# Will this change to a Trainium2 kernel pass its check?

The kernel runs 3 model parts in a row (stable3, qwenmoe, mobilellm) on the 8 cores of one Trainium2 chip. It is written with Tile and Bass and kept as a source tree under src/, which a build step joins into one file. The check builds it, runs it in the instruction-level simulator with the race detector on, and compares the outputs with a reference. The source before the change passes.

## The change

~~~diff
--- a/src/mobilellm/config.py
+++ b/src/mobilellm/config.py
@@ -36,5 +36,5 @@
         main, rest = w[:, 0:128].rearrange("r p n -> p r n"), w[:, 128:MINE]
         out.append(Load(f"mo_{name}", [128, TILES, 384], lambda t, main=main, rest=rest: [(t[:, 0:8, :], main), (t[:, 8, :], rest)]))
     wd = ins["mobilellm_w_down"].rearrange("(k p) n -> p k n", p=128)
-    return out + [Load("mo_down", [128, HID, D], lambda t: [(t[:], wd)])]
+    return out + [Load("mo_down", [128, HID, D], lambda t: [(t[..., a:a + 384], wd[..., a:a + 384]) for a in (0, 384, 768)])]
 
--- a/src/schedule.py
+++ b/src/schedule.py
@@ -17,7 +17,7 @@
 def loads(ins):
     b = qwenmoe_config.loads_down(ins, "b", qwenmoe_config.B)
     return (stable3_config.loads(ins) + qwenmoe_config.loads_in(ins) + qwenmoe_config.loads_down(ins, "a", qwenmoe_config.A)
-            + stable3_rest.loads(ins) + b[:1] + mobilellm_config.loads_project(ins) + mobilellm_config.loads_past(ins, "k")
+            + stable3_rest.loads(ins) + mobilellm_config.loads_project(ins) + mobilellm_config.loads_past(ins, "k") + b[:1]
             + mobilellm_config.loads_past(ins, "v") + b[1:3] + mobilellm_config.loads_out(ins) + b[3:] + mobilellm_config.loads_mlp(ins))
 def run(tc, ins, outs):
     kit = Kit(tc, ins, outs)
@@ -36,16 +36,16 @@
     vectors.spread(kit)
     head.run(kit)
     x.at("h2").slots_to_all(mem["ht2"], mem["h2t"], mem["ss2_all"], mem["ss2_row"])
-    qwenmoe.run(kit, "mo_k")
+    qwenmoe.run(kit, "qw_down_b0")
     x.at("y1 parts").features_to_owners(mem["gotf"], mem["part2"], MINE, hold=True)
     stable3_rest.run(kit)
-    qwenmoe.rest(kit, (0,))
     x.at("row parts").rows_to_owners((mem["got2"], mem["part2"], 0, 1152), (mem["got_o"], mem["part_o"], 0, 512))
 def third_layer(kit, mem, x):
     nc, outs = kit.nc, kit.outs
     project.run(kit, "mo_up")
     x.at("qkv parts").sequences_to_owners(mem["gq"], mem["pq"])
     keys.run(kit)
+    qwenmoe.rest(kit, (0,))
     attend.run(kit)
     x.at("mix").slots_to_all(mem["mt_all"], mem["mt"])
     qwenmoe.rest(kit, (1, 2))
--- a/src/stable3/config.py
+++ b/src/stable3/config.py
@@ -8,7 +8,7 @@
 VEC = 0
 DOWN = (4, 5, 6, 7)
 MAIN = 2048
-PER_LOAD = 2
+DOWN_LOADS = [(0, 1), (2, 3), (4,), (5,), (6,)]
 def loads(ins):
     out = []
     for c in range(CHUNKS):
@@ -16,9 +16,9 @@
             w = ins[f"stable3_w_{name}"].rearrange("(c p j) n -> c p (j n)", p=128, j=J)[c]
             out.append(Load(f"st_{name}{c}", [128, J * F], lambda t, w=w: [(t[:], w)]))
     wd = ins["stable3_w_down"]
-    for d in range(3):
-        src = wd[256 * d:256 * d + 256, 0:MAIN].rearrange("(k p) n -> p k n", p=128)
-        out.append(Load(f"st_down{d}", [128, PER_LOAD, MAIN], lambda t, src=src: [(t[:], src)]))
-    out.append(Load("st_down3", [96, 1, MAIN], lambda t: [(t[:, 0, :], wd[768:864, 0:MAIN])]))
+    for d, tiles in enumerate(DOWN_LOADS):
+        rows, first = HID[tiles[0]], 128 * tiles[0]
+        src = wd[first:first + rows * len(tiles), 0:MAIN].rearrange("(k p) n -> p k n", p=rows)
+        out.append(Load(f"st_down{d}", [rows, len(tiles), MAIN], lambda t, src=src: [(t[:], src)]))
     return out
 
--- a/src/stable3/down.py
+++ b/src/stable3/down.py
@@ -1,22 +1,20 @@
 from src.common.evacuate import deal
 from src.common.products import along
-from src.stable3.config import DOWN, HID
+from src.stable3.config import DOWN, DOWN_LOADS, HID
 def seed(kit):
     mem = kit.mem
     for n, b in enumerate(DOWN):
         along(kit, [mem.bank[b][:96, :]], kit.c16["eighth"][:96, 0:96], [mem["x_all"][:, 512 * n:512 * n + 512]], True, False)
 def matmuls(kit, hid_ready):
     nc, mem, pe, stream = kit.nc, kit.mem, kit.lines["pe"], kit.stream
-    for i in range(7):
-        load = f"st_down{i // 2}"
-        if i % 2 == 0:
-            w = stream.wait(nc.tensor, load)
-        kit.lines["dve"].wait(nc.tensor, hid_ready[i])
-        mms = along(kit, [mem.bank[b][:96, :] for b in DOWN], mem["hid1"][:HID[i], i, :],
-                    [w[:HID[i], i % 2, 512 * n:512 * n + 512] for n in range(4)], False, i == 6)
-        if i % 2 == 1 or i == 6:
-            stream.free(mms[-1], load)
-    return [(pe, pe.inc(mm)) for mm in mms[:3]] + [(kit.lines["freed"], stream.count_of("st_down3"))]
+    for d, tiles in enumerate(DOWN_LOADS):
+        w = stream.wait(nc.tensor, f"st_down{d}")
+        for k, i in enumerate(tiles):
+            kit.lines["dve"].wait(nc.tensor, hid_ready[i])
+            mms = along(kit, [mem.bank[b][:96, :] for b in DOWN], mem["hid1"][:HID[i], i, :],
+                        [w[:, k, 512 * n:512 * n + 512] for n in range(4)], False, i == 6)
+        stream.free(mms[-1], f"st_down{d}")
+    return [(pe, pe.inc(mm)) for mm in mms[:3]] + [(kit.lines["freed"], stream.count_of("st_down4"))]
 def store(kit, done):
     mem = kit.mem
     return deal(kit, [(line, count, mem["part1"][:, 512 * n:512 * n + 512], mem.bank[DOWN[n]][:96, :]) for n, (line, count) in enumerate(done)],
--- a/src/stable3/layer.py
+++ b/src/stable3/layer.py
@@ -12,7 +12,7 @@
             lines["vin"].inc(nc.scalar.dma_start(out=mem["vec_in"][5 * i:5 * i + 5, :], in_=src), 16)
         pool = lines["pool"]
         pool.wait(nc.gpsimd, pool.inc(nc.gpsimd.memset(mem["minus_half"][:], -0.5)))
-        kit.stream.issue("st_down3")
+        kit.stream.issue("st_down4")
         vectors.load(kit)
         std = norm.stats(kit)
         vectors.made(kit)
--- a/src/stable3/rest.py
+++ b/src/stable3/rest.py
@@ -2,6 +2,7 @@
 from src.common.lines import section
 from src.common.products import along
 from src.common.stream import Load
+from src.common.warm import warm
 from src.stable3.config import HID, MAIN
 BANK = 3
 def loads(ins):
@@ -18,5 +19,6 @@
             mms = along(kit, [ps], mem["hid1"][:HID[i], i, :], [w[:HID[i], i, :]], False, i == 6)
         stream.free(mms[-1], "st_rest")
         shown = deal(kit, [(freed, stream.count_of("st_rest"), mem["part_o"][:], ps)])
-        ends(sec, shown, mem["x_all"], mem["hid1"], mem["tab16"], mem["part_o"], mem.bank[BANK])
+        warm(kit, 0, 7)
+        ends(sec, shown, mem["x_all"], mem["hid1"], mem["tab16"], mem["gain2"], mem["part_o"], mem.bank[0], mem.bank[BANK])
 
~~~

## Review

The diff moves b[:1] in the load order, splits the st_down loads, and passes gain2 and bank 0 to ends. To find out: where are stream functions, the names st_down, qw_down_b0, gain2 and the function ends defined or used in src/?

~~~text
$ grep -rnE 'class Stream|class Load|def issue|def ends|def warm|ends\(|warm\(|st_down|down_b|gain2|stream\.issue|qwenmoe\.r' src
src/qwenmoe/layer.py:10:            sec.ends(lines["pool"], lines["pool"].inc(nc.gpsimd.memset(mem[name][:], 0.0)), mem[name])
src/qwenmoe/layer.py:11:        kit.stream.issue(upto)
src/qwenmoe/layer.py:24:        warm(kit, 7, 2)
src/qwenmoe/layer.py:25:        ends(sec, shown, *(mem[t] for t in ("ht2", "silu2", "tmp2", "hid2", "gates", "part2", "place", "y0", "gain2", "tab16",
src/qwenmoe/layer.py:38:        ends(sec, shown, *tensors)
src/qwenmoe/head.py:21:        gained = dve.inc(nc.vector.tensor_tensor(out=h[:], in0=y0[:], in1=mem["gain2"][:], op=ALU.mult))
src/qwenmoe/head.py:34:        ends(sec, shown, *(mem[t] for t in ("got1", "sq2", "stat", "y0", "h2", "h2t", "tab16", "tab32", "gain2", "ss2_row")),
src/stable3/down.py:11:        load = f"st_down{i // 2}"
src/stable3/down.py:19:    return [(pe, pe.inc(mm)) for mm in mms[:3]] + [(kit.lines["freed"], stream.count_of("st_down3"))]
src/stable3/config.py:21:        out.append(Load(f"st_down{d}", [128, PER_LOAD, MAIN], lambda t, src=src: [(t[:], src)]))
src/stable3/config.py:22:    out.append(Load("st_down3", [96, 1, MAIN], lambda t: [(t[:, 0, :], wd[768:864, 0:MAIN])]))
src/stable3/layer.py:15:        kit.stream.issue("st_down3")
src/stable3/layer.py:20:            sec.ends(pool, pool.inc(nc.gpsimd.memset(mem[name][:], 0.0)), mem[name])
src/stable3/layer.py:28:        kit.stream.issue(upto)
src/stable3/layer.py:31:                sec.ends(line, line.total, mem[name])
src/stable3/layer.py:33:                sec.ends(line, line.total, mem.bank[b])
src/stable3/layer.py:35:            sec.ends(lines["small"], lines["small"].total, mem[name])
src/stable3/layer.py:37:            sec.ends(pool, pool.total, mem[name])
src/stable3/layer.py:38:        sec.ends(lines["place"], lines["place"].total, mem["place32"])
src/stable3/rest.py:21:        ends(sec, shown, mem["x_all"], mem["hid1"], mem["tab16"], mem["part_o"], mem.bank[BANK])
src/mobilellm/mlp.py:56:        warm(kit, SPARE, 1)
src/mobilellm/mlp.py:59:        names = ("h4a", "h4b", "ss_all", "stat", "minus_half", "rdiag", "r4", "gate4", "up4", "silu4", "hid4", "part4", "gain2", "tab16", "tab32")
src/mobilellm/mlp.py:60:        ends(sec, shown, *(mem[t] for t in names), *(mem.bank[b] for b in (GATE, UP, SUM, SCALE, *DOWN)))
src/mobilellm/project.py:49:        stream.issue(upto, hold=(kit.lines["pe"], folded))
src/mobilellm/project.py:50:        warm(kit, SPARE, 3)
src/mobilellm/project.py:56:        ends(sec, shown, *(mem[t] for t in ("gotf", "xt", "xg", "sq3", "pq", "ga", "gain2", "tab16", "tab32")),
src/mobilellm/finish.py:16:            sec.ends(dve, done, mem[name])
src/mobilellm/finish.py:17:        sec.ends(dve, done, mem.bank[SUM])
src/mobilellm/attend.py:40:        names = ("gq", "stat", "qk", "v_new", "qt", "turn", "sparse", "kt", "p", "pb", "pt", "dg", "pn", "mt", "gain2", "tab16", "tab32", "minus_half")
src/mobilellm/attend.py:41:        ends(sec, mix(kit, shown), *(mem[t] for t in names), *(mem.bank[b] for b in {*QK, V, SS, FLIP, ROT, SCORES, MIX, PN}))
src/mobilellm/softmax.py:14:    warm(kit, ROT, 5)
src/mobilellm/out.py:17:                    stream.issue(upto, hold=(pe, pe.inc(mm)))
src/mobilellm/out.py:35:            sec.ends(dve, done, mem[name])
src/mobilellm/out.py:37:            sec.ends(dve, done, mem.bank[b])
src/mobilellm/keys.py:30:        ends(sec, shown, mem["kt"], mem["tab16"], *(mem.bank[b] for b in KEY_FLIP))
src/schedule.py:39:    qwenmoe.run(kit, "mo_k")
src/schedule.py:42:    qwenmoe.rest(kit, (0,))
src/schedule.py:51:    qwenmoe.rest(kit, (1, 2))
src/schedule.py:56:    qwenmoe.rest(kit, (3,))
src/common/evacuate.py:11:def ends(sec, shown, *tensors):
(57 lines in all)
~~~

The last result listed the callers: qwenmoe/layer.py, stable3/layer.py and the ends calls, with ends at common/evacuate.py:11. From stream.issue, stream.wait and count_of in the diff: where are the stream, Kit, warm and ordering helpers in src/common?

~~~text
$ grep -rnE '^(class|def|from|import)|    def |[A-Z_]+ = ' src/common
src/common/flip.py:1:from src.common.kit import BF16
src/common/flip.py:2:def flip(kit, bank, views, width, pitch=None):
src/common/evacuate.py:1:def deal(kit, jobs, order="dve act"):
src/common/evacuate.py:11:def ends(sec, shown, *tensors):
src/common/products.py:1:def across(kit, spots, weights, tokens, first, last):
src/common/products.py:6:class Spot:
src/common/products.py:7:    def __init__(self, bank, rows, at, width=96):
src/common/products.py:9:def along(kit, outs, hidden, rows, start, stop):
src/common/products.py:11:def fold(kit, bank, sel, parts, width, opens=True):
src/common/warm.py:1:def warm(kit, bank, count):
src/common/kit.py:1:import concourse.bass as bass
src/common/kit.py:2:from concourse import mybir
src/common/kit.py:5:ALU = mybir.AluOpType
src/common/kit.py:6:ACT = mybir.ActivationFunctionType
src/common/kit.py:7:AX = mybir.AxisListType
src/common/kit.py:9:CORES = 8
src/common/kit.py:10:class Kit:
src/common/kit.py:11:    def __init__(self, tc, ins, outs):
src/common/outputs.py:1:from src.common.evacuate import deal, ends
src/common/outputs.py:2:from src.common.lines import section
src/common/outputs.py:3:from src.common.products import fold
src/common/outputs.py:4:def rows(kit, name, got, first, blocks, width, bank):
src/common/arena.py:1:from contextlib import ExitStack
src/common/arena.py:2:from src.common.consts import WIDTH
src/common/arena.py:3:from src.common.kit import BF16, F32
src/common/arena.py:4:FIXED = {
src/common/arena.py:21:ZONES = {
src/common/arena.py:33:RING = 111 * 1024
src/common/arena.py:34:def size_of(shape, dtype):
src/common/arena.py:39:class Arena:
src/common/arena.py:40:    def __init__(self, nc):
src/common/arena.py:55:    def put(self, name, shape, dtype, at):
src/common/arena.py:58:    def __getitem__(self, name):
src/common/lines.py:1:from contextlib import contextmanager
src/common/lines.py:2:class Line:
src/common/lines.py:3:    def __init__(self, tc, name):
src/common/lines.py:8:    def inc(self, inst, n=1):
src/common/lines.py:12:    def wait(self, engine, count):
src/common/lines.py:14:class Section:
src/common/lines.py:15:    def __init__(self):
(103 lines in all)
~~~

The listing was cut at 40 of 103 lines and did not reach stream, though the diff imports src.common.stream; it placed Arena and a RING constant of 111 KiB in src/common/arena.py. The load order and sizes change, so ring wrap and issue order matter: how does stream.py place loads, wait, free and issue them, and on which engine does issue block?

~~~text
$ cat -n src/common/stream.py | sed -n '1,75p'
1	from dataclasses import dataclass, field
2	from src.common.arena import RING, size_of
3	from src.common.kit import BF16
4	from src.common.lines import Line
5	SEMS = 16
6	@dataclass
7	class Load:
8	    name: str
9	    shape: list
10	    pieces: object
11	    tensor: object = None
12	    ready: int = 0
13	    line: object = None
14	    after: int = -1
15	    dmas: list = field(default_factory=list)
16	class Stream:
17	    def __init__(self, kit, loads):
18	        self.kit, self.loads, self.issued, self.released = kit, loads, 0, 0
19	        self.by_name = {ld.name: ld for ld in loads}
20	        self.lines = [Line(kit.tc, f"load{i}") for i in range(SEMS)]
21	        for line in self.lines:
22	            kit.lines[line.name] = line
23	        self.freed = kit.lines["freed"] = Line(kit.tc, "freed")
24	        self.plan()
25	    def plan(self):
26	        at, spans, counts = 0, [], [0] * SEMS
27	        for i, ld in enumerate(self.loads):
28	            n = size_of(ld.shape, BF16)
29	            if at + n > RING:
30	                at = 0
31	            ld.tensor = self.kit.mem.put(f"w{i}", ld.shape, BF16, self.kit.mem.ring_at + at)
32	            ld.after = max([i - SEMS] + [k for k, (a, b) in enumerate(spans) if a < at + n and at < b])
33	            spans.append((at, at + n))
34	            at += n
35	            ld.line, ld.dmas = self.lines[i % SEMS], ld.pieces(ld.tensor)
36	            counts[i % SEMS] += 16 * len(ld.dmas)
37	            ld.ready = counts[i % SEMS]
38	        for i in range(1, len(self.loads)):
39	            self.loads[i].after = max(self.loads[i].after, self.loads[i - 1].after)
40	    def issue(self, upto, hold=None):
41	        sync = self.kit.nc.sync
42	        if hold:
43	            hold[0].wait(sync, hold[1])
44	        last = self.loads.index(self.by_name[upto])
45	        while self.issued <= last:
46	            ld = self.loads[self.issued]
47	            if ld.after >= 0:
48	                self.freed.wait(sync, ld.after + 1)
49	            for dst, src in ld.dmas:
50	                count = ld.line.inc(sync.dma_start(out=dst, in_=src), 16)
51	            assert count == ld.ready
52	            self.issued += 1
53	    def wait(self, engine, name):
54	        ld = self.by_name[name]
55	        ld.line.wait(engine, ld.ready)
56	        return ld.tensor
57	    def free(self, inst, name):
58	        assert self.loads[self.released].name == name, (name, self.loads[self.released].name)
59	        self.released += 1
60	        self.freed.inc(inst)
61	    def count_of(self, name):
62	        return self.loads.index(self.by_name[name]) + 1
63	    def begin(self):
64	        self.first = self.released, self.issued
65	    def ends(self, sec):
66	        for i in range(self.first[0], self.released):
67	            sec.ends(self.freed, i + 1, self.loads[i].tensor)
68	        for ld in self.loads[max(self.released, self.first[1]):self.issued]:
69	            sec.ends(ld.line, ld.ready, ld.tensor)
~~~

stream.py lines 57-60 assert that loads are freed in list order, line 32 derives after from ring overlap, line 48 blocks the sync engine on freed, and line 43 blocks it on the line passed as hold. From the moved b[:1] and qwenmoe.rest: in src/schedule.py, what complete order do the layers and exchanges have?

~~~text
$ cat -n src/schedule.py | sed -n '1,70p'
1	from concourse.engine_type import EngineType
2	from src.common import consts, outputs, vectors
3	from src.common.arena import Arena
4	from src.common.exchange import Exchange, mine_pieces, row_pieces
5	from src.common.kit import Kit
6	from src.common.lines import Line
7	from src.common.stream import Stream
8	from src.mobilellm import attend, finish, keys, mlp, out, project
9	from src.mobilellm import config as mobilellm_config
10	from src.mobilellm.config import MINE
11	from src.qwenmoe import config as qwenmoe_config
12	from src.qwenmoe import head
13	from src.qwenmoe import layer as qwenmoe
14	from src.stable3 import config as stable3_config
15	from src.stable3 import layer as stable3
16	from src.stable3 import rest as stable3_rest
17	def loads(ins):
18	    b = qwenmoe_config.loads_down(ins, "b", qwenmoe_config.B)
19	    return (stable3_config.loads(ins) + qwenmoe_config.loads_in(ins) + qwenmoe_config.loads_down(ins, "a", qwenmoe_config.A)
20	            + stable3_rest.loads(ins) + b[:1] + mobilellm_config.loads_project(ins) + mobilellm_config.loads_past(ins, "k")
21	            + mobilellm_config.loads_past(ins, "v") + b[1:3] + mobilellm_config.loads_out(ins) + b[3:] + mobilellm_config.loads_mlp(ins))
22	def run(tc, ins, outs):
23	    kit = Kit(tc, ins, outs)
24	    mem = kit.mem = Arena(kit.nc)
25	    kit.lines = {name: Line(tc, name) for name in ("xin", "tab", "vin", "small", "place", "pe", "act", "dve", "pool")}
26	    with mem.stack, tc.manual_schedule(engines={EngineType.Pool, EngineType.SP}), Exchange(kit) as x:
27	        kit.stream = Stream(kit, loads(ins))
28	        consts.embed(kit)
29	        first_layer(kit, mem, x)
30	        second_layer(kit, mem, x)
31	        third_layer(kit, mem, x)
32	def first_layer(kit, mem, x):
33	    stable3.run(kit, "qw_up31")
34	    x.at("y0 parts").rows_to_owners((mem["got1"], mem["part1"], 0, 2048))
35	def second_layer(kit, mem, x):
36	    vectors.spread(kit)
37	    head.run(kit)
38	    x.at("h2").slots_to_all(mem["ht2"], mem["h2t"], mem["ss2_all"], mem["ss2_row"])
39	    qwenmoe.run(kit, "mo_k")
40	    x.at("y1 parts").features_to_owners(mem["gotf"], mem["part2"], MINE, hold=True)
41	    stable3_rest.run(kit)
42	    qwenmoe.rest(kit, (0,))
43	    x.at("row parts").rows_to_owners((mem["got2"], mem["part2"], 0, 1152), (mem["got_o"], mem["part_o"], 0, 512))
44	def third_layer(kit, mem, x):
45	    nc, outs = kit.nc, kit.outs
46	    project.run(kit, "mo_up")
47	    x.at("qkv parts").sequences_to_owners(mem["gq"], mem["pq"])
48	    keys.run(kit)
49	    attend.run(kit)
50	    x.at("mix").slots_to_all(mem["mt_all"], mem["mt"])
51	    qwenmoe.rest(kit, (1, 2))
52	    outputs.rows(kit, "y1a", "got2", 0, 3, 384, 1)
53	    outputs.rows(kit, "y0r", "got_o", 0, 1, 512, 7)
54	    out.run(kit, "mo_down")
55	    x.at("h4").mine_to_all(mem["h4a"], mem["h4b"], mem["pay"], mem["ss_row"], mem["ss_all"])
56	    qwenmoe.rest(kit, (3,))
57	    mlp.run(kit)
58	    x.at("rest parts").rows_to_owners((mem["got2"], mem["part2"], 1152, 2048))
59	    x.at("rows").to_rank0(row_pieces(mem["out0"], mem["y0"], 4, 512) + row_pieces(mem["out0"], mem["y0r"], 1, 512, 2048)
60	                          + row_pieces(mem["out1"], mem["y1a"], 3, 384))
61	    x.at("mlp parts").features_to_owners(mem["got4"], mem["part4"], MINE)
62	    nc.sync.dma_start(out=outs[0][:, :], in_=mem["out0"][:])
63	    nc.sync.dma_start(out=outs[1][:, 0:1152], in_=mem["out1"][:])
64	    outputs.rows(kit, "y1b", "got2", 1152, 2, 448, 6)
65	    x.at("rest rows").to_rank0(row_pieces(mem["out1b"], mem["y1b"], 2, 448))
66	    finish.run(kit)
67	    x.at("y2 rows").to_rank0(mine_pieces(mem["out2"], mem["y2"], MINE))
68	    nc.sync.dma_start(out=outs[1][:, 1152:], in_=mem["out1b"][:])
69	    nc.sync.dma_start(out=outs[2][:, :], in_=mem["out2"][:])
~~~

The diff passes qw_down_b0 instead of mo_k to qwenmoe.run and moves rest(0) to after keys. The first listing showed their calls in src/schedule.py and ends calls in src/qwenmoe/layer.py: which banks, tiles, waits and ends do run and rest use?

~~~text
$ cat -n src/qwenmoe/layer.py | sed -n '1,45p'
1	from src.common.evacuate import ends
2	from src.common.lines import section
3	from src.common.warm import warm
4	from src.qwenmoe import down, experts, scale
5	from src.qwenmoe.config import A, B, DOWN_A, DOWN_B, EXPERTS
6	def run(kit, upto):
7	    nc, mem, lines = kit.nc, kit.mem, kit.lines
8	    with section(kit, "qwenmoe") as sec:
9	        for name in ("sparse", "kt"):
10	            sec.ends(lines["pool"], lines["pool"].inc(nc.gpsimd.memset(mem[name][:], 0.0)), mem[name])
11	        kit.stream.issue(upto)
12	        down.seed(kit, DOWN_A, A)
13	        ready = scale.roots(kit)
14	        read, hid = [lines["dve"].entry] * 2, [lines["dve"].entry]
15	        for e in range(EXPERTS):
16	            experts.matmuls(kit, e, [] if e < 2 else [(lines["dve"], read[e])])
17	            if e == 0:
18	                scaled = scale.spread(kit, ready)
19	            done, shown = experts.hidden(kit, e, scaled, read[e], hid[e])
20	            read.append(done)
21	            hid.append(shown)
22	        done = down.matmuls(kit, "a", DOWN_A, A, hid[1:])
23	        shown = down.store(kit, DOWN_A, A, done, mem["part2"])
24	        warm(kit, 7, 2)
25	        ends(sec, shown, *(mem[t] for t in ("ht2", "silu2", "tmp2", "hid2", "gates", "part2", "place", "y0", "gain2", "tab16",
26	                                          "tab32", "gs2", "ss2_all", "var2", "r2_own", "r2_cols", "minus_half")), *mem.bank)
27	def rest(kit, some):
28	    mem, freed = kit.mem, kit.lines["freed"]
29	    with section(kit, f"qw_rest{some[0]}") as sec:
30	        if 0 in some:
31	            down.seed(kit, DOWN_B, B)
32	        done = down.matmuls(kit, "b", DOWN_B, B, experts=some)
33	        tensors = [mem["hid2"], *(mem.bank[b] for b in DOWN_B)] + [mem["place"], mem["y0"]] * (0 in some)
34	        shown = [(freed, freed.total)]
35	        if 3 in some:
36	            shown = down.store(kit, DOWN_B, B, done, mem["part2"])
37	            tensors.append(mem["part2"])
38	        ends(sec, shown, *tensors)
~~~

The diff gave the order: project and keys now come before rest(0), which layer.py 31-33 shows seeding DOWN_B from place and y0. Open hazards: y0 or place overlaid early, DOWN_B banks shared with keys, freeing order, ring reuse, sync blocked in issue. From loads in the diff: what shapes, names and constants fix the ring and banks?

~~~text
$ grep -rnE 'Load\(|^[A-Z][A-Z0-9_]*(, [A-Z0-9_*]+)* = |^        for \w+(, \w+)? in .*(CHUNKS|EXPERTS|range|DOWN)|^    for (\w+(, \w+)?) in .*(name|CHUNKS|past|experts)' src
src/qwenmoe/down.py:21:    for e in experts:
src/qwenmoe/experts.py:4:PARTS = ((128, 0, 192), (96, 192, 288))
src/qwenmoe/experts.py:12:        for h in range(HALVES):
src/qwenmoe/config.py:2:D, F = 2048, 352
src/qwenmoe/config.py:3:EXPERTS = 4
src/qwenmoe/config.py:4:J = 2
src/qwenmoe/config.py:5:TILES = 16
src/qwenmoe/config.py:6:CHUNKS = TILES // J
src/qwenmoe/config.py:7:HID = [128, 128, 96]
src/qwenmoe/config.py:8:FOLD, SUM, FLIP = (0, 1), 2, (3, 4)
src/qwenmoe/config.py:9:SCALE = 7
src/qwenmoe/config.py:10:GATE, UP = (0, 2), (1, 3)
src/qwenmoe/config.py:11:HALVES = 2
src/qwenmoe/config.py:12:STEP = CHUNKS // HALVES
src/qwenmoe/config.py:13:A = [(0, 384), (384, 384), (768, 384)]
src/qwenmoe/config.py:14:B = [(1152, 448), (1600, 448)]
src/qwenmoe/config.py:15:DOWN_A, DOWN_B = (4, 5, 6), (5, 6)
src/qwenmoe/config.py:25:                out.append(Load(f"qw_{name}{e}{h}", [128, STEP, J * F], lambda t, src=src: [(t[:], src)]))
src/qwenmoe/config.py:36:        out.append(Load(f"qw_down_{part}{e}", [128, 3, end - first], pieces))
src/qwenmoe/layer.py:15:        for e in range(EXPERTS):
src/stable3/norm.py:28:    for c in range(CHUNKS):
src/stable3/norm.py:43:    for c in range(CHUNKS):
src/stable3/norm.py:53:        for j in range(J):
src/stable3/config.py:2:D, F = 2560, 864
src/stable3/config.py:3:CHUNKS, J = 5, 4
src/stable3/config.py:4:TILES = CHUNKS * J
src/stable3/config.py:5:HID = [128] * 6 + [96]
src/stable3/config.py:6:GATE, UP = (0, 1), (2, 3)
src/stable3/config.py:7:FLIP = (4, 5, 6, 7)
src/stable3/config.py:8:VEC = 0
src/stable3/config.py:9:DOWN = (4, 5, 6, 7)
src/stable3/config.py:10:MAIN = 2048
src/stable3/config.py:11:PER_LOAD = 2
src/stable3/config.py:14:    for c in range(CHUNKS):
src/stable3/config.py:17:            out.append(Load(f"st_{name}{c}", [128, J * F], lambda t, w=w: [(t[:], w)]))
src/stable3/config.py:21:        out.append(Load(f"st_down{d}", [128, PER_LOAD, MAIN], lambda t, src=src: [(t[:], src)]))
src/stable3/config.py:22:    out.append(Load("st_down3", [96, 1, MAIN], lambda t: [(t[:, 0, :], wd[768:864, 0:MAIN])]))
src/stable3/rest.py:6:BANK = 3
src/stable3/rest.py:10:    return [Load("st_rest", [128, 7, 512], lambda t: [(t[:, 0:6, :], src), (t[:96, 6, :], wd[768:864, MAIN:])])]
src/stable3/rest.py:17:        for i in range(7):
(100 lines in all)
~~~

The grep gave shapes in qwenmoe/config.py and stable3, DOWN_B as banks 5 and 6, and BANK 3; it was cut before mobilellm. From the hunk in src/mobilellm/config.py: what are the load shapes, the order and names of project and past loads, and the bank constants such as KEY_FLIP?

~~~text
$ cat -n src/mobilellm/config.py | sed -n '1,42p'
1	from src.common.stream import Load
2	D, MINE = 1152, 144
3	SEQ, GROUPS, HEADS, E = 6, 6, 3, 64
4	PAIRS = SEQ * GROUPS // 2
5	PITCH = 134
6	KEYS = 193
7	NEW = 96
8	TILES = 9
9	HID = 3
10	ROWS_MINE = [(0, 128), (128, 16)]
11	PROJECT = (0, 1, 2, 3, 4)
12	XT, SQ = 7, 7
13	SPARE = 4
14	KEY_FLIP = (0, 1)
15	QK, V, SS, FLIP, ROT, SCORES, MIX, PN = (0, 3), 1, 2, 4, 7, 0, 2, 1
16	def loads_project(ins):
17	    def pieces(t):
18	        out = []
19	        for i, (first, rows) in enumerate(ROWS_MINE):
20	            at = 0
21	            for name, width in (("q", D), ("k", 384), ("v", 384)):
22	                out.append((t[:rows, i, at:at + width], ins[f"mobilellm_w_{name}"][first:first + rows, :]))
23	                at += width
24	        return out
25	    return [Load("mo_qkv", [128, 2, 1920], pieces)]
26	def loads_past(ins, name):
27	    src = ins[f"mobilellm_{name}_past"].rearrange("b g (p h) e -> p (b g) (h e)", h=2)
28	    return [Load(f"mo_{name}", [96, 36, 128], lambda t: [(t[:], src)])]
29	def loads_out(ins):
30	    src = ins["mobilellm_w_o"].rearrange("(k p) n -> p k n", p=128)
31	    return [Load("mo_o", [128, TILES, MINE], lambda t: [(t[:], src)])]
32	def loads_mlp(ins):
33	    out = []
34	    for name in ("gate", "up"):
35	        w = ins[f"mobilellm_w_{name}"].rearrange("(r f) n -> r f n", f=MINE)
36	        main, rest = w[:, 0:128].rearrange("r p n -> p r n"), w[:, 128:MINE]
37	        out.append(Load(f"mo_{name}", [128, TILES, 384], lambda t, main=main, rest=rest: [(t[:, 0:8, :], main), (t[:, 8, :], rest)]))
38	    wd = ins["mobilellm_w_down"].rearrange("(k p) n -> p k n", p=128)
39	    return out + [Load("mo_down", [128, HID, D], lambda t: [(t[:], wd)])]
~~~

mobilellm/config.py shows mobilellm banks 0-4 and 7, so none equals DOWN_B's 5 and 6, and the shapes of seven loads, mo_qkv to mo_down, for the ring order. Still open: place and y0, read later by rest(0), and hid2, gain2, hid1. From arena.py, found by the common grep: what other tensors lie on these bytes?

~~~text
$ cat -n src/common/arena.py | sed -n '1,62p'
1	from contextlib import ExitStack
2	from src.common.consts import WIDTH
3	from src.common.kit import BF16, F32
4	FIXED = {
5	    "tab32": ([128, WIDTH], F32), "tab16": ([128, WIDTH], BF16), "place": ([128, 4, 96], BF16), "minus_half": ([128, 12], F32),
6	    "stat": ([128, 64], F32), "x_all": ([96, 2560], BF16), "vec_in": ([10, 512], BF16), "rows": ([4, 864], BF16), "gates_in": ([96, 3], BF16), "vec1f": ([128, 2, 20], F32),
7	    "hid1": ([128, 7, 96], BF16), "y0": ([128, 512], BF16), "gain2": ([128, 512], BF16), "gates": ([128, 4, 96], F32), "ss2_row": ([1, 12], F32),
8	    "ss2_all": ([8, 12], F32), "var2": ([8, 12], F32), "r2_own": ([8, 12], F32),
9	    "hid2": ([128, 12, 96], BF16), "part2": ([96, 2048], BF16), "part_o": ([96, 512], BF16),
10	    "got2": ([96, 2048], BF16), "got_o": ([96, 512], BF16), "y1a": ([96, 384], BF16), "y1b": ([64, 448], BF16), "y0r": ([32, 512], BF16),
11	    "xt": ([128, 2, 48], BF16), "xg": ([128, 2, 48], BF16), "sq3": ([128, 2, 48], F32), "ga": ([128, 2], F32), "turn": ([128, 128], BF16),
12	    "gm": ([128, 2], F32), "qk": ([128, 384], BF16), "v_new": ([32, 384], BF16), "qt": ([128, 3, 4, 6], BF16),
13	    "p": ([108, 193], F32), "pb": ([108, 193], BF16), "pt": ([96, 2, 108], BF16), "dg": ([108, 108], BF16), "pn": ([6, 108], BF16),
14	    "mt": ([128, 9, 6], BF16), "mt_all": ([128, 8, 54], BF16), "x2": ([128, 2, 48], F32), "sq4": ([128, 2, 48], F32), "pay": ([128, 2, 48], BF16),
15	    "ss_row": ([1, 48], F32), "ss_all": ([8, 48], F32), "h4a": ([128, 8, 48], BF16), "h4b": ([128, 48], BF16), "rdiag": ([48, 48], F32),
16	    "r4": ([128, 48], F32), "gate4": ([128, 144], F32), "up4": ([128, 144], F32), "silu4": ([128, 144], F32), "hid4": ([128, 3, 48], BF16),
17	    "part4": ([48, 1152], BF16), "got4": ([48, 8, 144], BF16), "y2": ([48, 144], BF16), "out2": ([48, 1152], BF16),
18	    "got1": ([96, 2048], BF16), "ht2": ([128, 8, 192], BF16), "gotf": ([48, 8, 144], BF16), "gq": ([48, 1922], BF16),
19	    "out0": ([96, 2560], BF16), "out1": ([96, 1152], BF16), "out1b": ([96, 896], BF16),
20	}
21	ZONES = {
22	    "low": {
23	        "z1": (0, [96, 2560], BF16), "ht1": (5120, [128, 20, 96], BF16), "silu1": (8960, [128, 672], F32), "part1": (11648, [96, 2048], BF16),
24	        "kt": (0, [128, 18, 194], BF16), "sparse": (7008, [128, 18 * 134], BF16), "pq": (11840, [48, 1922], BF16), 
25	    },
26	    "high": {
27	        "h2": (0, [128, 512], BF16), "h2t": (1024, [128, 16, 12], BF16), "turn_parts": (1408, [128, 2, 128], F32), "sq2": (2432, [128, 512], F32),
28	        "place32": (4480, [128, 4, 96], F32),
29	        "silu2": (0, [128, 2, 288], F32), "tmp2": (2304, [128, 288], F32),
30	        "gs2": (3456, [128, 288], F32), "r2_cols": (4608, [8, 96], F32),
31	    },
32	}
33	RING = 111 * 1024
34	def size_of(shape, dtype):
35	    n = 4 if dtype == F32 else 2
36	    for d in shape[1:]:
37	        n *= d
38	    return -(-n // 32) * 32
39	class Arena:
40	    def __init__(self, nc):
41	        self.nc, self.stack, self.t = nc, ExitStack(), {}
42	        self.start = -(-nc.sbuf_base // 32) * 32
43	        at = 0
44	        for name, (shape, dtype) in FIXED.items():
45	            self.put(name, shape, dtype, at)
46	            at += size_of(shape, dtype)
47	        for uses in ZONES.values():
48	            for name, (offset, shape, dtype) in uses.items():
49	                self.put(name, shape, dtype, at + offset)
50	            at += max(offset + size_of(shape, dtype) for offset, shape, dtype in uses.values())
51	        self.ring_at = at
52	        self.total = at + RING
53	        self.fence = self.stack.enter_context(nc.sbuf_tensor("arena", [128, self.total // 2], BF16))
54	        self.bank = [self.stack.enter_context(nc.psum_tensor(f"bank{i}", [128, 512], F32)) for i in range(8)]
55	    def put(self, name, shape, dtype, at):
56	        self.t[name] = self.nc.alloc_sbuf_tensor_at(name, shape, dtype, offset=self.start + at)
57	        return self.t[name]
58	    def __getitem__(self, name):
59	        return self.t[name]
~~~

arena.py puts place, y0, gain2, hid2, hid1, x_all, part2 and part_o in FIXED, summed without overlap at lines 44-46, so no other tensor in these zones overlays them. Still open: free order around keys, where rest(0) now follows. From keys.run in the schedule hunk: does keys.py free mo_k, and what does it wait on and end?

~~~text
$ cat -n src/mobilellm/keys.py | sed -n '1,40p'
1	from src.common.evacuate import deal, ends
2	from src.common.kit import BF16
3	from src.common.lines import section
4	from src.mobilellm.config import E, KEY_FLIP, NEW, PAIRS
5	def run(kit):
6	    nc, mem, pe, stream = kit.nc, kit.mem, kit.lines["pe"], kit.stream
7	    with section(kit, "mo_keys") as sec:
8	        raw = stream.wait(nc.tensor, "mo_k")
9	        shown = []
10	        for n, first in enumerate(range(0, PAIRS, 5)):
11	            pairs = range(first, min(PAIRS, first + 5))
12	            ps = mem.bank[KEY_FLIP[n % 2]][:].bitcast(BF16)
13	            if n >= 2:
14	                shown[n - 2][0].wait(nc.tensor, shown[n - 2][1])
15	            for i in pairs:
16	                for half in range(2):
17	                    at = 192 * (i - first) + 96 * half
18	                    for g in range(2):
19	                        op = nc.tensor.transpose(ps[64 * g:64 * g + 64, at:at + 96], raw[:, 2 * i + g, E * half:E * half + E],
20	                                                 kit.c16["ident"][:96, 0:96], tile_position=(0, 64 * g))
21	            if i == PAIRS - 1:
22	                stream.free(op, "mo_k")
23	                done = (kit.lines["freed"], stream.count_of("mo_k"))
24	            else:
25	                done = (pe, pe.inc(op))
26	            m = len(pairs)
27	            src = ps[:, 0:192 * m].rearrange("p (i h s) -> p i h s", i=m, h=2)
28	            dst = mem["kt"][:, first:first + m, 0:2 * (NEW + 1)].rearrange("p i (h s) -> p i h s", h=2)[:, :, :, 0:NEW]
29	            shown += deal(kit, [(*done, dst, src)], ("dve", "act")[n % 2])
30	        ends(sec, shown, mem["kt"], mem["tab16"], *(mem.bank[b] for b in KEY_FLIP))
~~~

keys.py frees mo_k at line 22, and its ends at line 30 name kt, tab16 and banks 0 and 1, so rest(0) on banks 5 and 6 meets none of them there. Open: Ellipsis indexing in the mo_down hunk, leftover PER_LOAD, where mo_qkv is freed, who touches place, y0 and gain2, and warm's operands. What lines does src/ hold on these?

~~~text
$ grep -rnE '\[\.\.\.,|PER_LOAD|stream\.free|hold\b|mem\["(place|y0|gain2)"\]|matmul\(.*(bank|gain2|tab16)|range\(count\)' src
src/qwenmoe/down.py:16:        along(kit, [mem.bank[banks[i]][:96, at:at + width]], mem["place"][:, n, :], [mem["y0"][:, src:src + width]], i not in seen, False)
src/qwenmoe/down.py:36:        stream.free(mm, load)
src/qwenmoe/experts.py:19:            stream.free(mm, load)
src/qwenmoe/config.py:35:            return [(dst[..., a:b], src[..., a:b]) for a, b in cuts for dst, src in ((t[:, 0:2, :], main), (t[:96, 2, :], tail))]
src/qwenmoe/layer.py:33:        tensors = [mem["hid2"], *(mem.bank[b] for b in DOWN_B)] + [mem["place"], mem["y0"]] * (0 in some)
src/qwenmoe/head.py:10:    st, y0, h = mem["stat"], mem["y0"], mem["h2"]
src/qwenmoe/head.py:21:        gained = dve.inc(nc.vector.tensor_tensor(out=h[:], in0=y0[:], in1=mem["gain2"][:], op=ALU.mult))
src/qwenmoe/head.py:32:        summed = pe.inc(nc.tensor.matmul(mem.bank[SUM][0:1, 0:12], lhsT=st[:, 40:41], rhs=kit.c32["same32"][:, 0:12], start=True, stop=True))
src/qwenmoe/scale.py:14:    mm = nc.tensor.matmul(mem.bank[SCALE][:, 0:96], lhsT=kit.c32["ones"][:8, :], rhs=mem["r2_cols"][:], start=True, stop=True)
src/stable3/down.py:18:            stream.free(mms[-1], load)
src/stable3/config.py:11:PER_LOAD = 2
src/stable3/config.py:21:        out.append(Load(f"st_down{d}", [128, PER_LOAD, MAIN], lambda t, src=src: [(t[:], src)]))
src/stable3/rest.py:19:        stream.free(mms[-1], "st_rest")
src/stable3/gate_up.py:29:            stream.free(mm, load)
src/mobilellm/queries.py:15:    nc.tensor.matmul(mem.bank[SS][:32, 0:1], lhsT=kit.c32["fold6"][:48, 0:32], rhs=squares, start=True, stop=True)
src/mobilellm/queries.py:16:    summed = pe.inc(nc.tensor.matmul(mem.bank[SS][:108, 1:2], lhsT=kit.c32["rows18"][:48, :], rhs=squares, start=True, stop=True))
src/mobilellm/queries.py:17:    v_folded = pe.inc(nc.tensor.matmul(mem.bank[V][0:32, 0:384], lhsT=sel, rhs=gq[:, 1536:1920], start=True, stop=True))
src/mobilellm/queries.py:32:    turned = pe.inc(nc.tensor.matmul(mem.bank[ROT][:, 0:72], lhsT=mem["turn"][:], rhs=mem["qt"][:].rearrange("p j c b -> p (j c b)"),
src/mobilellm/mlp.py:13:    total = pe.inc(nc.tensor.matmul(mem.bank[SUM][:48, 0:1], lhsT=mem["ss_all"][:], rhs=kit.c32["ones"][:8, 0:1], start=True, stop=True))
src/mobilellm/mlp.py:26:        stream.free(mm, f"mo_{name}")
src/mobilellm/mlp.py:29:            spread = kit.lines["pe"].inc(nc.tensor.matmul(mem.bank[SCALE][:, 0:48], lhsT=kit.c32["ones"][:48, :], rhs=mem["rdiag"][:],
src/mobilellm/mlp.py:49:    stream.free(mms[-1], "mo_down")
src/mobilellm/project.py:12:            mm = nc.tensor.matmul(mem.bank[XT][:rows, 64 * i:64 * i + 48], lhsT=mem["gotf"][:, r, first:first + rows],
src/mobilellm/project.py:42:    stream.free(mms[-1], "mo_qkv")
src/mobilellm/project.py:49:        stream.issue(upto, hold=(kit.lines["pe"], folded))
src/mobilellm/finish.py:8:            nc.tensor.matmul(mem.bank[SUM][:48, first:first + rows], lhsT=mem["x2"][:rows, i, :], rhs=kit.c32["ident"][:rows, 0:rows],
src/mobilellm/finish.py:11:            mm = nc.tensor.matmul(mem.bank[SUM][:48, 0:144], lhsT=kit.c16["ident"][:48, 0:48], rhs=mem["got4"][:, r, :], start=False, stop=r == 7,
src/mobilellm/attend.py:23:    stream.free(mm, "mo_v")
src/mobilellm/softmax.py:11:        mm = nc.tensor.matmul(mem.bank[SCORES][:, 0:KEYS], lhsT=mem["sparse"][:, 128 * i:128 * i + 128], rhs=mem["kt"][:, i, 0:KEYS],
src/mobilellm/softmax.py:40:    spread = pe.inc(nc.tensor.matmul(mem.bank[PN][:SEQ, 0:108], lhsT=kit.c16["own6"][:108, :], rhs=mem["dg"][:], start=True, stop=True))
src/mobilellm/out.py:14:                mm = nc.tensor.matmul(mem.bank[OUT][:rows, 64 * i:64 * i + 48], lhsT=w[:, k, first:first + rows], rhs=mix[:, k],
src/mobilellm/out.py:17:                    stream.issue(upto, hold=(pe, pe.inc(mm)))
src/mobilellm/out.py:18:        stream.free(mm, "mo_o")
src/mobilellm/out.py:31:            mm = nc.tensor.matmul(mem.bank[SUM][0:1, 0:48], lhsT=kit.c32["ones"][:rows, 0:1], rhs=sq[:rows, i, :], start=i == 0, stop=i == 1)
src/mobilellm/keys.py:22:                stream.free(op, "mo_k")
src/schedule.py:40:    x.at("y1 parts").features_to_owners(mem["gotf"], mem["part2"], MINE, hold=True)
src/schedule.py:59:    x.at("rows").to_rank0(row_pieces(mem["out0"], mem["y0"], 4, 512) + row_pieces(mem["out0"], mem["y0r"], 1, 512, 2048)
src/common/products.py:14:        mm = kit.nc.tensor.matmul(bank[32 * n:32 * n + 32, 0:width], lhsT=sel, rhs=part, start=opens, stop=True, tile_position=(0, 32 * n))
src/common/warm.py:2:    for _ in range(count):
src/common/warm.py:3:        kit.nc.tensor.matmul(kit.mem.bank[bank][:], lhsT=kit.c16["ident"], rhs=kit.mem["gain2"][:], start=True, stop=True)
(53 lines in all)
~~~

config.py:35 in qwenmoe uses an Ellipsis on slices, not on a whole tensor; PER_LOAD has no use outside the hunk; project frees mo_qkv at line 42; warm reads ident and gain2 and writes the bank it is given. Open: row parts now issued before rest(0), with y1 parts held. From schedule.py line 4: which engines, semaphores and waits does exchange.py use?

~~~text
$ cat -n src/common/exchange.py | sed -n '1,80p'
1	import concourse.bass as bass
2	from concourse.engine_type import EngineType
3	from concourse.replica_groups import get_cc_xor_peer_info
4	from src.common.kit import CORES, F32
5	LANDINGS = {
6	    "y0 parts": ("got1",), "h2": ("ht2", "ss2_all"), "y1 parts": ("gotf",), "qkv parts": ("gq",), "row parts": ("got2", "got_o"), "mix": ("mt_all",),
7	    "h4": ("h4a", "h4b", "ss_all"), "rest parts": ("got2",), "rows": ("out0", "out1"), "mlp parts": ("got4",), "rest rows": ("out1b",),
8	    "y2 rows": ("out2",),
9	}
10	class Exchange:
11	    def __init__(self, kit):
12	        self.kit, self.mem = kit, kit.mem
13	        names = dict.fromkeys(t for ts in LANDINGS.values() for t in ts)
14	        self.opened = kit.tc.collective(replica_groups=[list(range(CORES))], shared_outs=[kit.mem[t][:] for t in names], sems=len(LANDINGS))
15	    def __enter__(self):
16	        self.cc = self.opened.__enter__()
17	        self.sem = dict(zip(LANDINGS, self.cc.sems))
18	        return self
19	    def __exit__(self, *what):
20	        return self.opened.__exit__(*what)
21	    def at(self, name):
22	        self.came, self.tensors = self.sem[name], [self.mem[t] for t in LANDINGS[name]]
23	        return self
24	    def broadcast(self, dst, src, **pattern):
25	        return self.cc.remote_dma_broadcast_einops(dst, src, remote_sem=self.came, **pattern)
26	    def expect(self, count, hold=False):
27	        self.cc.wait_inc(self.came, count, acquire=[t[:] for t in self.tensors], block_collective=hold)
28	    def rows_to_owners(self, *blocks):
29	        n = 0
30	        for dst, src, a, b in blocks:
31	            for half in range(2):
32	                rows = slice(48 * half, 48 * half + 48)
33	                n += self.broadcast(dst[rows, a:b], src[rows, a:b], rearrange="R (S t) n -> S (R t) n", sizes={"t": 6})
34	        self.expect(n)
35	    def features_to_owners(self, dst, src, width, hold=False):
36	        self.expect(self.broadcast(dst[:], src[0:48, 0:CORES * width], rearrange="R q (S n) -> S q R n", sizes={"n": width}), hold)
37	    def sequences_to_owners(self, dst, src):
38	        self.expect(self.broadcast(dst[:].bitcast(F32), src[:].bitcast(F32), rearrange="R (S t) n -> S (R t) n", sizes={"t": 6}))
39	    def slots_to_all(self, dst, src, rows=None, row=None):
40	        flat = src[:] if len(src.shape) == 2 else src[:].rearrange("p k t -> p (k t)")
41	        n = self.broadcast(dst[:], flat, repeat="R p f -> S p R f")
42	        if row is not None:
43	            n += self.broadcast(rows[:], row[:], repeat="R o f -> S (R o) f")
44	        self.expect(n)
45	    def mine_to_all(self, slots, stack, pay, row, rows):
46	        n = self.broadcast(slots[:], pay[:, 0, :], repeat="R p f -> S p R f")
47	        n += self.broadcast(stack[:], pay[:16, 1, :], repeat="R q f -> S (R q) f")
48	        n += self.broadcast(rows[:], row[:], repeat="R o f -> S (R o) f")
49	        self.expect(n)
50	    def to_rank0(self, pieces):
51	        for arm in self.kit.tc.SwitchCoreId([EngineType.Pool], n=128):
52	            rank = arm.logical % CORES
53	            peer = get_cc_xor_peer_info(arm.logical, rank, node_id_4=arm.node_id_4)
54	            to = {"rid": peer.peer_routing_id, "pnc": peer.peer_pid, "write_sem": self.came.sem}
55	            moves = [([bass.Src(src)], [bass.Dst(place(rank), **to)]) for place, src in pieces]
56	            engines = [e for e in range(16) if peer.peer_dma_mask >> e & 1]
57	            hands = [moves[i::len(engines)] for i in range(min(len(engines), len(moves)))]
58	            self.cc.remote_dma_fused([bass.RemoteDMATransfer(pieces=hand, dma_engine_mask=1 << e) for e, hand in zip(engines, hands)])
59	            if rank == 0:
60	                come = [get_cc_xor_peer_info(arm.logical + r, r, node_id_4=arm.node_id_4).peer_dma_mask for r in range(CORES)]
61	                self.expect(sum(min(bin(m).count("1"), len(moves)) for m in come))
62	def row_pieces(out, src, blocks, width, first=0):
63	    def place(half, n):
64	        return lambda r: out[48 * half + 6 * r:48 * half + 6 * r + 6, first + width * n:first + width * n + width]
65	    return [(place(half, n), src[32 * n + 6 * half:32 * n + 6 * half + 6, 0:width]) for n in range(blocks) for half in range(2)]
66	def mine_pieces(out, src, width):
67	    def place(n):
68	        return lambda r: out[6 * n:6 * n + 6, width * r:width * r + width]
69	    return [(place(n), src[6 * n:6 * n + 6, :]) for n in range(CORES)]
~~~

exchange.py sets block_collective only for y1 parts, and LANDINGS gives got2 and got_o to row parts, none of them a tile of rest(0). One open point is the mo_down hunk, which indexes a whole SBUF tensor t with an Ellipsis. What do the index functions in lib/concourse say of an Ellipsis on a tensor handle?

~~~text
$ grep -rnE 'Ellipsis|ellipsis|def __getitem__' lib/concourse
(library or docs, not printed)
~~~

The grep pointed to lib/concourse/tensor_handle.pyi:42, whose stub types the index key of a tensor handle as Any and the result as an AP; its body was not shown, so Ellipsis there is likely, not proved, safe. Src line qwenmoe/config.py:35 already uses it on slices. What does the check of the changed kernel give?

## Verdict

1. The change splits st_down into five loads, moves qw_down_b0 behind mo_k, delays rest(0) until after keys, warms bank 0 and cuts mo_down into three pieces.
2. Free order, the main risk: stream.py:58 asserts list order. rest.py:19 frees st_rest, project.py:42 mo_qkv, keys.py:22 mo_k, then rest(0) b0, then attend.py:23 mo_v. This matches the new list.
3. Ring: the rules in stream.py:28-34 put b0 at 7680+9216=16896 up to 22272 (5376 bytes); mo_v starts at 22272. Later loads stay above it and end at 70944, below 113664, so none overwrites b0.
4. Sync blocking: b0 is load 38; 38-16=22, and its overlap reaches load 20, so it waits for 23 frees. The stable3 loads, 0 to 14, give the first 15 and the expert matmuls in qwenmoe.run the other eight (experts.py:19), before project.
5. Banks: DOWN_B is 5 and 6; mobilellm project, keys and attend use 0-4 and 7 (config.py:11-15). The seed's place and y0, and hid2, are FIXED in arena.py without overlays.
6. Warm reads ident and gain2, writes bank 0; ends declares gain2 and bank 0. Project's first use of bank 0 is likely on the same tensor engine. lines.py was not read, so section waits stay open.
7. Row parts send part2 columns below 1152 and part_o; rest(0) writes neither (layer.py:35-37).
8. The mo_down pieces cover 1152 columns; ready counts 16 per piece (stream.py:36). Ellipsis on a handle is likely accepted.

Forecast: passes.

## The check

~~~text
tile_stack_stable3_qwenmoe_mobilellm.py: 38 modules, 1338 lines
Relative error of output 0 in the simulator: 3.066e-03
Relative error of output 1 in the simulator: 4.715e-03
Relative error of output 2 in the simulator: 6.189e-03
1 passed
~~~

## What the pass rests on

The changed kernel passed with errors of 3.066e-03, 4.715e-03 and 6.189e-03; that does not show whether lines.py waits carry it. One choice made by the split is count_of("st_down4") in stable3/down.py, which guards the read of the fourth down bank. How does deal in common/evacuate.py use that count, and on which engines?

~~~text
$ cat -n src/common/evacuate.py | sed -n '1,20p'
1	def deal(kit, jobs, order="dve act"):
2	    nc = kit.nc
3	    engines = {"dve": (nc.vector, nc.vector.tensor_copy), "act": (nc.scalar, nc.scalar.copy)}
4	    names, out = order.split(), []
5	    for i, (line, count, dst, src) in enumerate(jobs):
6	        name = names[i % len(names)]
7	        eng, copy = engines[name]
8	        line.wait(eng, count)
9	        out.append((kit.lines[name], kit.lines[name].inc(copy(out=dst, in_=src))))
10	    return out
11	def ends(sec, shown, *tensors):
12	    last = {}
13	    for line, count in shown:
14	        last[line] = max(count, last.get(line, 0))
15	    for line, count in last.items():
16	        for t in tensors:
17	            sec.ends(line, count, t)
~~~

The count passed to it belongs to the last matmul of along, called in stable3/down.py and defined in common/products.py by the earlier grep: in which order does along issue its matmuls over the banks, and does it return them in that order?

~~~text
$ cat -n src/common/products.py | sed -n '1,20p'
1	def across(kit, spots, weights, tokens, first, last):
2	    mm = None
3	    for spot, w in zip(spots, weights):
4	        mm = kit.nc.tensor.matmul(spot.ap, lhsT=w, rhs=tokens, start=first and spot.opens, stop=last, skip_group_check=True)
5	    return mm
6	class Spot:
7	    def __init__(self, bank, rows, at, width=96):
8	        self.ap, self.opens = bank[:rows, at:at + width], at == 0
9	def along(kit, outs, hidden, rows, start, stop):
10	    return [kit.nc.tensor.matmul(out, lhsT=hidden, rhs=row, start=start, stop=stop, skip_group_check=True) for out, row in zip(outs, rows)]
11	def fold(kit, bank, sel, parts, width, opens=True):
12	    mm = None
13	    for n, part in enumerate(parts):
14	        mm = kit.nc.tensor.matmul(bank[32 * n:32 * n + 32, 0:width], lhsT=sel, rhs=part, start=opens, stop=True, tile_position=(0, 32 * n))
15	    return mm
~~~

The store in the changed stable3/down.py builds the jobs: which line holds the count, and which order of engines does store give to deal?

~~~text
$ cat -n src/stable3/down.py | sed -n '1,24p'
1	from src.common.evacuate import deal
2	from src.common.products import along
3	from src.stable3.config import DOWN, DOWN_LOADS, HID
4	def seed(kit):
5	    mem = kit.mem
6	    for n, b in enumerate(DOWN):
7	        along(kit, [mem.bank[b][:96, :]], kit.c16["eighth"][:96, 0:96], [mem["x_all"][:, 512 * n:512 * n + 512]], True, False)
8	def matmuls(kit, hid_ready):
9	    nc, mem, pe, stream = kit.nc, kit.mem, kit.lines["pe"], kit.stream
10	    for d, tiles in enumerate(DOWN_LOADS):
11	        w = stream.wait(nc.tensor, f"st_down{d}")
12	        for k, i in enumerate(tiles):
13	            kit.lines["dve"].wait(nc.tensor, hid_ready[i])
14	            mms = along(kit, [mem.bank[b][:96, :] for b in DOWN], mem["hid1"][:HID[i], i, :],
15	                        [w[:, k, 512 * n:512 * n + 512] for n in range(4)], False, i == 6)
16	        stream.free(mms[-1], f"st_down{d}")
17	    return [(pe, pe.inc(mm)) for mm in mms[:3]] + [(kit.lines["freed"], stream.count_of("st_down4"))]
18	def store(kit, done):
19	    mem = kit.mem
20	    return deal(kit, [(line, count, mem["part1"][:, 512 * n:512 * n + 512], mem.bank[DOWN[n]][:96, :]) for n, (line, count) in enumerate(done)],
21	                "act dve")
~~~

Answers: deal waits on the given line and count before each copy; along issues and returns matmuls in bank order; store's order is act, dve. The fourth job, bank 7, thus falls to dve and waits on freed for st_down4, line 17. Does the kernel fail when that count is taken one load too early?

The new split makes st_down4 the last st_down load, and line 17 of stable3/down.py gives the copy of bank 7 the freed count 15, which the very last down matmul raises. With st_down3 the count is 14, reached after hidden tile 5. The vector engine then has only its earlier wait on pe for the second matmul of tile 6, so its copy of bank 7 into part1 has no order against the fourth matmul of tile 6 on the tensor engine. The race detector should report a write and a read of bank 7 without order.

~~~diff
--- a/src/stable3/down.py
+++ b/src/stable3/down.py
@@ -14,7 +14,7 @@
             mms = along(kit, [mem.bank[b][:96, :] for b in DOWN], mem["hid1"][:HID[i], i, :],
                         [w[:, k, 512 * n:512 * n + 512] for n in range(4)], False, i == 6)
         stream.free(mms[-1], f"st_down{d}")
-    return [(pe, pe.inc(mm)) for mm in mms[:3]] + [(kit.lines["freed"], stream.count_of("st_down4"))]
+    return [(pe, pe.inc(mm)) for mm in mms[:3]] + [(kit.lines["freed"], stream.count_of("st_down3"))]
 def store(kit, done):
     mem = kit.mem
     return deal(kit, [(line, count, mem["part1"][:, 512 * n:512 * n + 512], mem.bank[DOWN[n]][:96, :]) for n, (line, count) in enumerate(done)],
~~~

Data race: the simulator likely stops with RaceCondition on bank7, between the last stable3 down matmul on the tensor engine and the copy into part1 on the vector engine.

~~~text
tile_stack_stable3_qwenmoe_mobilellm.py: 38 modules, 1338 lines
E   concourse.bass_interp.WorkerRaceCondition: Worker process crashed during simulation: 1 (exit code 1), 2 (exit code 1), 3 (exit code 1), 4 (exit code 1), 5 (exit code 1), 6 (exit code 1), 7 (exit code 1), 8 (exit code 1)
E   Worker 1 raised bass_rust.PsumBankConflict: PSUM bank conflict (core 0): DVE READ(bank7) and the earlier PE WRITE(bank7) both use PSUM bank 7, partitions 0-31, and nothing orders them: the earlier instruction is PE instruction #336 and engine DVE is only synchronized with PE instructions through #334. Two engines may not access one 2048-byte PSUM bank within the same 32-partition quadrant at the same time, reads included and whether or not their bytes overlap (here partitions 0-95 on PE and 0-95 on DVE): the bank is one single-ported RAM per partition and the hardware does not arbitrate. On trn2 the NEFF runs to completion and NRT reports TRAINIUM_NC_ERROR_TYPE_PSUM_COLLISION (NRT_EXEC_COMPLETED_WITH_ERR, code 1004), a colliding read can return corrupted data and a colliding Activation or DVE write is mostly dropped; measured for every pairing of a PE write, an Activation read or write and a DVE read or write in one block, clean across quadrants and across banks. Order the two with a semaphore wait, or put them on different banks. (neuron-cc's scheduler fences such pairs, in a pa
E   Prior Instruction I-711 :  PE Matmult out=[dt.float32@bank7_set:[[512, 96], [1, 512]]] in=[dt.bfloat16@timed_kernel/w14_195_set+1536:[[2048, 96], [1, 512]], dt.bfloat16@timed_kernel/hid1_104_set+576:[[672, 96], [1, 96]]] start_tensor_calc=False stop_tensor_calc=True tile_size=(128, 128) tile_position=(0, 0)  update:S[freed]++1 layer=timed_kernel
E   Current Instruction I-719 : DVE TensorCopy wait:S[freed]>=14 out=[dt.bfloat16@timed_kernel/part1_163_set+1536:[[2048, 96], [1, 512]]] in=[dt.float32@bank7_set:[[512, 96], [1, 512]]]  update:S[dve]++1 layer=timed_kernel
E   Prior WRITE AP: PhysicalAccessPattern(ap=[[512, 96], [1, 512]], offset=0, dtype=dt.float32, dynamic_ap_info=None, memref='bank7', memsetref='bank7_set', shape_register=None, bass_ap=None)
E   Current READ AP: PhysicalAccessPattern(ap=[[512, 96], [1, 512]], offset=0, dtype=dt.float32, dynamic_ap_info=None, memref='bank7', memsetref='bank7_set', shape_register=None, bass_ap=None)
E   Prior Instruction Traceback:
E     File "test_sim_stack_stable3_qwenmoe_mobilellm.py", line 1161, in test_tile_stack_stable3_qwenmoe_mobilellm
E       _rtest()
E     File "test_sim_stack_stable3_qwenmoe_mobilellm.py", line 867, in test_tile_stack_stable3_qwenmoe_mobilellm
E       _ret = tile_stack_stable3_qwenmoe_mobilellm_kernel(tc, ins, outs)
E     File "src/main.py:6, in tile_stack_stable3_qwenmoe_mobilellm_kernel
E       schedule__run(tc, ins, outs)
E     File "src/schedule.py:29, in schedule__run
E       schedule__first_layer(kit, mem, x)
E     File "src/schedule.py:33, in schedule__first_layer
E       stable3_layer__run(kit, "qw_up31")
E     File "src/stable3/layer.py:26, in stable3_layer__run
E       done = stable3_down__matmuls(kit, hid)
E     File "src/stable3/down.py:14, in stable3_down__matmuls
E       mms = common_products__along(kit, [mem.bank[b][:96, :] for b in stable3_config__DOWN], mem["hid1"][:stable3_config__HID[i], i, :],
E     File "src/common/products.py:10, in common_products__along
E       return [kit.nc.tensor.matmul(out, lhsT=hidden, rhs=row, start=start, stop=stop, skip_group_check=True) for out, row in zip(outs, rows)]
E   Current Instruction Traceback:
E     File "test_sim_stack_stable3_qwenmoe_mobilellm.py", line 1161, in test_tile_stack_stable3_qwenmoe_mobilellm
E       _rtest()
E     File "test_sim_stack_stable3_qwenmoe_mobilellm.py", line 867, in test_tile_stack_stable3_qwenmoe_mobilellm
E       _ret = tile_stack_stable3_qwenmoe_mobilellm_kernel(tc, ins, outs)
E     File "src/main.py:6, in tile_stack_stable3_qwenmoe_mobilellm_kernel
E       schedule__run(tc, ins, outs)
E     File "src/schedule.py:29, in schedule__run
E       schedule__first_layer(kit, mem, x)
E     File "src/schedule.py:33, in schedule__first_layer
E       stable3_layer__run(kit, "qw_up31")
E     File "src/stable3/layer.py:27, in stable3_layer__run
E       stable3_down__store(kit, done)
E     File "src/stable3/down.py:20, in stable3_down__store
E       return common_evacuate__deal(kit, [(line, count, mem["part1"][:, 512 * n:512 * n + 512], mem.bank[stable3_config__DOWN[n]][:96, :]) for n, (line, count) in enumerate(done)],
E     File "src/common/evacuate.py:9, in common_evacuate__deal
E       out.append((kit.lines[name], kit.lines[name].inc(copy(out=dst, in_=src))))
E   (The other workers' errors are in this exception's `raised`, and on stderr.)
1 failed
~~~

## Why

The split in src/stable3/config.py makes st_down4 the last st_down load; in src/stable3/down.py its last matmul, on bank7, raises freed. The vector engine's copy of bank7 into part1 waits on freed at count_of("st_down4"), and the check passed. With count_of("st_down3") in that one place the copy waited for freed>=14 and the run failed: worker 1 raised PsumBankConflict, where the forecast had named RaceCondition, because nothing ordered the DVE read of bank7 after the PE write of I-711, which itself raises freed. The runs do not isolate the other parts of the change: the moved qw_down_b0, the later rest(0), the warm matmuls on bank 0 and the three mo_down pieces. In these runs the bank7 copy held when its freed count was that of the last st_down load, and failed when it was that of the load before.

Read before the verdict: src/common/stream.py:1-75, src/schedule.py:1-70, src/qwenmoe/layer.py:1-45, src/mobilellm/config.py:1-42, src/common/arena.py:1-62, src/mobilellm/keys.py:1-40, src/common/exchange.py:1-80.
